# Will this change to a Trainium2 kernel pass its check?

The kernel runs 3 model parts in a row (persimmon, moonl, qwen317) on the 8 cores of one Trainium2 chip. It is written with Tile and Bass and kept as a source tree under src/, which a build step joins into one file. The check builds it, runs it in the instruction-level simulator with the race detector on, and compares the outputs with a reference. The source before the change passes.

## The change

~~~diff
--- a/src/persimmon/attention.py
+++ b/src/persimmon/attention.py
@@ -2,7 +2,7 @@
 from src.persimmon.config import HEAD, HEADS
 class View:
     prefix, heads, chunks, chunks_a_step = "p_", HEADS, 4, 1
-    fillers = {0: 4, 1: 3, 2: 3, 3: 3, 4: 2, 5: 2, 6: 1, 7: 1}
+    fillers = {0: 3, 1: 2, 2: 2, 3: 2, 4: 2, 5: 1, 6: 1}
     def __init__(self, job):
         self.job, self.mem = job, job.mem
         self.operands = [job.mem.qkT], [job.mem.v], [job.mem.wo]
--- a/src/schedule.py
+++ b/src/schedule.py
@@ -41,14 +41,15 @@
         advance(steps, 2)
         opening.all(5)
         m_plan.load_projections(job, [opening.full[5]])
+        opening.begin(5)
+        advance(steps, 1)
         opening.finish(4)
-        opening.flip(3, 5)
-        opening.begin(5)
+        opening.flip(3, 7)
         advance(steps, 2)
         opening.flip(4, 7)
         advance(steps, 1)
         opening.finish(5)
-        advance(steps, 1)
+        advance(steps, 2)
         opening.flip(5, 7)
         opening.close(7)
     return opening.own, steps
@@ -166,14 +167,14 @@
                     normed = m_middle.norm_rows(job, 0, m.ring(0, 1))
         assert next(steps, None) is None
         with job.section():
-            q_prepare.clear(job, [attention.read])
+            own, _ = m_enter.flip(job, 0, m.middle_normed, normed, "moonl_g_m", (m.banks[4], m.banks[5]))
+        x.gather(m.tokens0[:], own[:])
+        with job.section():
             job.key_marks = [None] * 8
             q_prepare.flip_keys(job, range(8), m.ring(2, 3))
-            own, _ = m_enter.flip(job, 0, m.middle_normed, normed, "moonl_g_m", (m.banks[4], m.banks[5]))
-        x.gather(m.tokens0[:], own[:])
-        with job.section():
             normed = m_middle.norm_rows(job, 1, m.ring(0, 1))
             q_prepare.flip_keys(job, range(8, 16), m.ring(2, 3))
+            q_prepare.clear(job, [attention.read])
         gate_up = m_mlp.GateUp(job)
         with job.section():
             own, _ = m_enter.flip(job, 1, m.middle_normed, normed, "moonl_g_m", (m.banks[4], m.banks[5]))
~~~

## Review

The change reorders the opening in src/schedule.py, moves q_prepare.clear and flip_keys, and lowers the fillers. What do lines 1 to 80 of src/schedule.py show about opening.flip, begin, finish and the steps advanced?

~~~text
$ cat -n src/schedule.py | sed -n '1,80p'
1	from src.common.attend import advance, finish
2	from src.moonl import attention as m_attention
3	from src.moonl import config as m_config
4	from src.moonl import enter as m_enter
5	from src.moonl import middle as m_middle
6	from src.moonl import mlp as m_mlp
7	from src.moonl import plan as m_plan
8	from src.moonl import project as m_project
9	from src.moonl import tail as m_tail
10	from src.persimmon import attention as p_attention
11	from src.persimmon import middle as p_middle
12	from src.persimmon import mlp as p_mlp
13	from src.persimmon import opening as p_opening
14	from src.persimmon import plan as p_plan
15	from src.persimmon import tail as p_tail
16	from src.qwen317 import attend as q_attend
17	from src.qwen317 import enter as q_enter
18	from src.qwen317 import finish as q_finish
19	from src.qwen317 import plan as q_plan
20	from src.qwen317 import prepare as q_prepare
21	from src.qwen317 import project as q_project
22	def numbered(m, name, numbers):
23	    return [getattr(m, f"{name}{i}") for i in numbers]
24	def sender(job):
25	    return lambda tile: getattr(job.mem, f"send{tile % 3}")
26	def persimmon_opening(job):
27	    m, x = job.mem, job.exchange
28	    with x.block([m.first0[:], m.first1[:]], sends=2):
29	        with job.section():
30	            opening = p_opening.Opening(job)
31	            opening.norm(0)
32	        x.gather(m.first0[:], m.flipped0[:])
33	        with job.section():
34	            opening.norm(1)
35	        x.gather(m.first1[:], m.flipped1[:])
36	    with job.section():
37	        opening.spread(p_plan.VECTORS + m_plan.VECTORS + q_plan.VECTORS)
38	        opening.arrange(0)
39	        opening.projections(range(5))
40	        steps = p_attention.begin(job).tiles(range(6), sender(job))
41	        advance(steps, 2)
42	        opening.all(5)
43	        m_plan.load_projections(job, [opening.full[5]])
44	        opening.finish(4)
45	        opening.flip(3, 5)
46	        opening.begin(5)
47	        advance(steps, 2)
48	        opening.flip(4, 7)
49	        advance(steps, 1)
50	        opening.finish(5)
51	        advance(steps, 1)
52	        opening.flip(5, 7)
53	        opening.close(7)
54	    return opening.own, steps
55	def persimmon_attention_up(job, own, steps):
56	    m, x = job.mem, job.exchange
57	    received = numbered(m, "recv", range(6))
58	    if True:
59	        for t in range(6):
60	            if t == 4:
61	                with job.section():
62	                    advance(steps, 1)
63	                    normed = p_middle.norm_rows(job, 0, own[0], m.ring(0, 1, 7))
64	                    p_middle.flip_half(job, 0, normed, (m.banks[0], m.banks[1]))
65	                x.gather(m.gathered0[:], m.flipped0[:])
66	            with job.section():
67	                _, rows, copies = finish(steps)
68	                job.result([rows], copies)
69	            x.scatter(received[t][:], rows[:])
70	        assert next(steps, None) is None
71	        up = p_mlp.Up(job)
72	        with job.section():
73	            up.blocks(0, range(0, 1))
74	            normed = p_middle.norm_rows(job, 1, own[1], m.ring(6, 7))
75	            up.blocks(0, range(1, 4))
76	            p_middle.flip_half(job, 1, normed, (m.banks[4], m.banks[5]))
77	        x.gather(m.gathered1[:], m.flipped1[:])
78	        with job.section():
79	            up.blocks(0, range(4, 8))
80	        with job.section():
~~~

Lines 41 to 53 show advances of 2, 2, 1 and 1 before, against 2, 1, 2, 1 and 2 after; begin(5) now precedes finish(4), and flip(3, 5) becomes flip(3, 7). Line 1 imports advance and finish from src/common/attend.py. What do its lines show about which steps yield and which banks are taken?

~~~text
$ cat -n src/common/attend.py | sed -n '1,80p'
1	from concourse import mybir
2	from src.common.arena import BF16, F32
3	from src.common.order import Ring, Slot, hold
4	from src.common.warm import keep
5	Op, Act = mybir.AluOpType, mybir.ActivationFunctionType
6	AX = mybir.AxisListType
7	def place(mem, prefix, at, phases):
8	    for i in range(2):
9	        mem.place(f"{prefix}probs{i}", (128, 768), BF16, at + 1536 * i, phases)
10	        mem.place(f"{prefix}probsT{i}", (128, 768), BF16, at + 3072 + 1536 * i, phases)
11	        mem.place(f"{prefix}mixT{i}", (128, 256), BF16, at + 6144 + 512 * i, phases)
12	    mem.place(f"{prefix}soft_room", (128, 8), F32, at + 7168, phases)
13	def advance(steps, n):
14	    for _ in range(n):
15	        assert next(steps) is None
16	def finish(steps):
17	    while (done := next(steps)) is None:
18	        pass
19	    return done
20	class Unit:
21	    def __init__(self, tile, head):
22	        self.tile, self.head, self.keys = tile, head, 128 * (tile + 1)
23	class Attention:
24	    def __init__(self, job, view):
25	        m = job.mem
26	        self.job, self.view = job, view
27	        self.score_banks = Ring([m.banks[0:2], m.banks[2:4]])
28	        self.flip_banks, self.mix_bank = m.ring(4, 5), m.banks[6]
29	        self.out_banks, self.late_banks = m.ring(7), m.ring(7, 0, 1, 2, 3)
30	        pair = lambda name: Ring([Slot(getattr(m, f"{view.prefix}{name}{i}")) for i in range(2)])
31	        self.probs, self.flips, self.mixes = pair("probs"), pair("probsT"), pair("mixT")
32	        self.room = getattr(m, f"{view.prefix}soft_room")
33	        self.rooms = Ring([self.room[:, 2 * i : 2 * i + 2] for i in range(4)])
34	        self.chunks, self.copies = [], []
35	    def tiles(self, tiles, send):
36	        units = [Unit(t, h) for t in tiles for h in range(self.view.heads)]
37	        n = len(units)
38	        for i in range(-2, n + 1):
39	            keep(self.job, self.out_banks.items[0], self.view.fillers.get(i, 0))
40	            if i + 2 < n:
41	                self.scores(units[i + 2])
42	            if 0 <= i + 1 < n:
43	                self.soften(units[i + 1])
44	            if 0 <= i < n:
45	                self.flip(units[i])
46	            if i >= 1:
47	                self.mix(units[i - 1])
48	            done = [self.output(self.out_banks) for _ in range(min(self.view.chunks_a_step, len(self.chunks)))]
49	            if i >= 1 and units[i - 1].head == self.view.heads - 1:
50	                self.collect(units[i - 1], send(units[i - 1].tile))
51	            yield done[-1] if done else None
52	        while self.chunks:
53	            yield self.output(self.late_banks)
54	    def scores(self, u):
55	        job, pe = self.job, self.job.pe
56	        u.banks = self.score_banks.next()
57	        u.pair = u.banks[0].pair
58	        job.touch(u.pair, job.mem.table16, *self.view.operands[0])
59	        hold(pe, u.banks[0].free, u.banks[1].free, *self.view.score_marks(u.tile))
60	        for start in range(0, u.keys, 512):
61	            stop = min(start + 512, u.keys)
62	            terms = self.view.score_terms(u.head, u.tile, slice(start, stop))
63	            for j, (q, k) in enumerate(terms):
64	                ends = stop < u.keys and j == len(terms) - 1
65	                pe.matmul(u.pair[:, start:stop], q, k, start=j == 0, stop=ends)
66	        u.scored = job.P.tick(pe.matmul(u.pair[:, u.keys - 128 : u.keys], job.ident, job.causal, start=False, stop=True))
67	    def soften(self, u):
68	        job = self.job
69	        u.probs, room = self.probs.next(), self.rooms.next()
70	        top, u.total = room[:, 0:1], room[:, 1:2]
71	        job.touch(u.pair, self.room, u.probs.t)
72	        u.p, s = u.probs.t[:, : u.keys], u.pair[:, : u.keys]
73	        hold(job.dve, u.scored)
74	        maxed = job.V.tick(job.dve.tensor_reduce(top, s, AX.X, Op.max, negate=True))
75	        hold(job.act, maxed, u.probs.free)
76	        u.exped = job.A.tick(job.act.activation(u.p, s, Act.Exp, bias=top, accum_out=u.total))
77	        u.banks[0].free = u.banks[1].free = u.exped
78	    def flip(self, u):
79	        job, dve, pe = self.job, self.job.dve, self.job.pe
80	        hold(dve, u.exped)
~~~

Line 13 of src/schedule.py imports src/persimmon/opening.py for all, begin, finish, flip and close. What banks and tiles do its lines show for finish(4), begin(5), flip(3, 7) and close(7)?

~~~text
$ cat -n src/persimmon/opening.py | sed -n '1,80p'
1	from src.common import norms, tables
2	from src.common.stream import Batch
3	from src.persimmon import norm_in, plan
4	from src.persimmon.qkv import project
5	from src.persimmon.rotate import Rotation, spread_rows
6	from src.persimmon.rotate import tables as turn_tables
7	class Opening:
8	    def __init__(self, job):
9	        m = self.mem = job.mem
10	        self.job = job
11	        job.touch(m.rows0, m.rows1)
12	        batches = [Batch(job, engine, f"own_rows{half}") for half, engine in enumerate((job.sp, job.act))]
13	        for j in range(3):
14	            for half, batch in enumerate(batches):
15	                plan.load_own_rows(job, half, j, batch)
16	        self.own = [[b.landed()] for b in batches]
17	        plan.load_inputs(job)
18	        tables.build(job)
19	        self.rows = Batch(job, job.act, "rows_landed")
20	        plan.load_rows(job, self.rows)
21	        job.act.preload_act_table_set("natural_log_exp_and_others")
22	        norms.constants(job)
23	        job.v_marks, job.qkT_marks = [None] * 6, [None] * 6
24	        self.rotation, self.sets, self.full, self.flipped = Rotation(job), {}, {}, {}
25	    def norm(self, half):
26	        job, m = self.job, self.mem
27	        normed = norm_in.norm_half(job, half, self.own[half])
28	        if not half:
29	            norm_in.columns(job)
30	        job.pe_ready = job.tables_ready
31	        norm_in.flip_half(job, half, normed, m.banks[4:6] if half else m.banks[6:8])
32	    def spread(self, vectors):
33	        tables.vectors(self.job, vectors)
34	        spread_rows(self.job, self.rows.landed(), self.mem.banks[2:4])
35	        turn_tables(self.job)
36	    def arrange(self, half):
37	        marks = norm_in.arrange(self.job, half)
38	        if half:
39	            plan.load_weights(self.job, marks[-2:])
40	            plan.load_bias_rows(self.job)
41	        self.flipped.update(dict.fromkeys(range(3 * half, 3 * half + 3), marks))
42	    def banks(self, t):
43	        return (self.mem.banks[7], self.mem.banks[6]) if t == 5 else (self.mem.banks[t % 3], self.mem.banks[3 + t % 3])
44	    def all(self, t):
45	        self.full[t] = project(self.job, t, self.flipped[t], *self.banks(t))
46	    def begin(self, t):
47	        self.sets[t] = self.rotation.begin(t, self.full[t], *self.banks(t))
48	    def finish(self, t):
49	        self.rotation.finish(self.sets[t])
50	    def flip(self, t, bank):
51	        self.rotation.flip(t, self.sets[t], self.mem.banks[bank])
52	    def projections(self, tiles):
53	        for t in tiles:
54	            self.all(t)
55	            if t == 1:
56	                self.arrange(1)
57	            self.begin(t)
58	            if t:
59	                self.finish(t - 1)
60	            if t > 1:
61	                self.flip(t - 2, 6 + t % 2)
62	    def close(self, bank):
63	        tables.columns(self.job, self.mem.banks[bank])
64	        self.job.result([self.mem.hT], [self.sets[5].flipped])
~~~

Line 5 of src/persimmon/opening.py imports Rotation from src/persimmon/rotate.py, for begin, finish and flip. What temporaries and PSUM banks do its lines show, and is anything shared between tile 4 and tile 5?

~~~text
$ cat -n src/persimmon/rotate.py | sed -n '1,80p'
1	from concourse import mybir
2	from src.common.norms import inverse_root
3	from src.common.order import Ring, hold
4	from src.persimmon.config import EPS, HEAD, SCALE, TILES, TURN
5	Op, Act = mybir.AluOpType, mybir.ActivationFunctionType
6	AX = mybir.AxisListType
7	PARTS = ((slice(0, TURN), slice(TURN, 2 * TURN), -1.0), (slice(TURN, 2 * TURN), slice(0, TURN), 1.0))
8	def spread_rows(job, landed, banks):
9	    m, pe = job.mem, job.pe
10	    job.touch(m.ones, m.small_rows, m.qkv_bias, m.head_gain, *(b.pair for b in banks))
11	    job.ones_ready = job.V.tick(job.dve.memset(m.ones[:], 1.0))
12	    hold(pe, job.ones_ready, landed)
13	    pe.matmul(banks[0].f32, m.ones[:1, :], m.small_rows[:, :512], start=True, stop=True)
14	    full = job.P.tick(pe.matmul(banks[1].f32[:, :384], m.ones[:1, :], m.small_rows[:, 512:], start=True, stop=True))
15	    hold(job.dve, full)
16	    banks[0].free = job.V.tick(job.dve.tensor_copy(m.qkv_bias[:, :512], banks[0].f32))
17	    hold(job.act, full)
18	    job.act.activation(m.qkv_bias[:, 512:], banks[1].f32[:, :256], Act.Copy)
19	    gains = m.head_gain[:].rearrange("p j e -> p (j e)")
20	    banks[1].free = job.A.tick(job.act.activation(gains, banks[1].f32[:, 256:384], Act.Copy))
21	    job.spread_marks = [banks[0].free, banks[1].free, landed]
22	def tables(job):
23	    m, pool, G = job.mem, job.pool, job.G
24	    job.touch(m.turn_a, m.turn_b, m.angles, m.head_gain)
25	    hold(pool, *job.spread_marks)
26	    cos, sin = m.angles[:, 0], m.angles[:, 1]
27	    for j, scale in ((0, SCALE), (1, 1.0)):
28	        every = lambda cut: m.head_gain[:, j, cut].unsqueeze(1).broadcast_to([128, TILES, cut.stop - cut.start])
29	        rest = slice(2 * TURN, HEAD)
30	        for to, other, sign in PARTS:
31	            pool.tensor_tensor(m.turn_a[:, :, j, to], cos, every(to), Op.mult)
32	            last = G.tick(pool.tensor_tensor(m.turn_b[:, :, j, to], sin, every(other), Op.mult))
33	            hold(pool, last)
34	            last = G.tick(pool.tensor_scalar(m.turn_b[:, :, j, to], m.turn_b[:, :, j, to], sign * scale, None, Op.mult))
35	        last = G.tick(pool.tensor_copy(m.turn_a[:, :, j, rest], every(rest)))
36	        if scale != 1.0:
37	            hold(pool, last)
38	            last = G.tick(pool.tensor_scalar(m.turn_a[:, :, j, :], m.turn_a[:, :, j, :], scale, None, Op.mult))
39	    job.turn_ready = last
40	class Scratch:
41	    def __init__(self, m, i):
42	        self.qk, self.turned, self.squares = (getattr(m, f"{n}{i}") for n in ("qk", "turned", "squares"))
43	        self.crossed, self.qkr, self.sums = (getattr(m, f"{n}{i}") for n in ("crossed", "qkr", "qk_sums"))
44	        self.squared = self.reduced = self.summed = self.flipped = self.ready = None
45	class Rotation:
46	    def __init__(self, job):
47	        self.job, self.sets = job, Ring([Scratch(job.mem, i) for i in range(2)])
48	    def begin(self, t, full, qk_bank, v_bank):
49	        job, m, s = self.job, self.job.mem, self.sets.next()
50	        dve, act, pool = job.dve, job.act, job.pool
51	        job.touch(m.qkv_bias, m.v, m.turn_a, m.turn_b, qk_bank.pair, v_bank.pair)
52	        job.touch(s.qk, s.turned, s.squares, s.crossed)
53	        hold(dve, full, s.squared, s.summed, *job.spread_marks)
54	        flat = s.qk[:].rearrange("p h e -> p (h e)")
55	        qk = qk_bank.free = job.V.tick(dve.tensor_tensor(flat, qk_bank.f32, m.qkv_bias[:, :512], Op.add))
56	        hold(act, qk, s.reduced)
57	        s.squared = job.A.tick(act.activation(s.squares[:], s.qk[:], Act.Square))
58	        v_bank.free = job.V.tick(dve.tensor_tensor(m.v[:, t, :], v_bank.f32[:, :256], m.qkv_bias[:, 512:], Op.add))
59	        job.v_marks[t] = v_bank.free
60	        four = lambda ap: ap.rearrange("p (j h) e -> p j h e", j=2)
61	        spread = lambda ap: ap.unsqueeze(2).broadcast_to([128, 2, 4, ap.shape[-1]])
62	        hold(pool, qk, job.turn_ready, s.ready)
63	        turned = job.G.tick(pool.tensor_tensor(four(s.turned[:]), four(s.qk[:]), spread(m.turn_a[:, t]), Op.mult))
64	        for to, other, _ in PARTS:
65	            crossed = four(s.crossed[:, :, to])
66	            last = job.G.tick(pool.tensor_tensor(crossed, four(s.qk[:, :, other]), spread(m.turn_b[:, t, :, to]), Op.mult))
67	        hold(pool, turned, last)
68	        both = s.turned[:, :, : 2 * TURN]
69	        s.summed = job.G.tick(pool.tensor_tensor(both, both, s.crossed[:], Op.add))
70	        return s
71	    def finish(self, s):
72	        job, dve = self.job, self.job.dve
73	        sums, scale = s.sums[:, :8], s.sums[:, 8:]
74	        job.touch(s.sums, s.qkr, s.squares, s.turned)
75	        hold(dve, s.squared)
76	        s.reduced = job.V.tick(dve.tensor_reduce(sums, s.squares[:], AX.X, Op.add))
77	        ready = inverse_root(job, scale, sums, 1.0 / HEAD, EPS, s.reduced)
78	        hold(dve, ready, s.summed, s.flipped)
79	        out = s.qkr[:].rearrange("p (h e) -> p h e", h=8)
80	        spread = scale.unsqueeze(2).broadcast_to([128, 8, HEAD])
~~~

Line 20 of src/schedule.py imports src/qwen317/prepare.py for flip_keys and clear. What memory do its lines write, which marks do they wait on, and does flip_keys write anything that clear should precede?

~~~text
$ cat -n src/qwen317/prepare.py | sed -n '1,80p'
1	from concourse import mybir
2	from src.common.order import hold
3	from src.qwen317.config import SCALE
4	Op = mybir.AluOpType
5	def flip_keys(job, sequences, banks):
6	    m, pe = job.mem, job.pe
7	    job.touch(m.kcache, m.table16)
8	    for pair in range(sequences.start // 2, sequences.stop // 2):
9	        bank = banks.next()
10	        job.touch(bank.pair)
11	        hold(pe, bank.free, job.kcache_marks[pair // 2])
12	        for i in range(8):
13	            src = m.kcache[:, 2 * pair + i // 4, 128 * (i % 4) : 128 * (i % 4) + 128]
14	            last = pe.transpose(bank.b16[:, 128 * i : 128 * i + 128], src, job.ident)
15	        full = job.P.tick(last)
16	        dst = m.kcache[:, 2 * pair : 2 * pair + 2, :].rearrange("p b k -> p (b k)")
17	        if pair % 2:
18	            hold(job.act, full)
19	            bank.free = job.A.tick(job.act.activation(dst, bank.b16, mybir.ActivationFunctionType.Copy))
20	        else:
21	            hold(job.dve, full)
22	            bank.free = job.V.tick(job.dve.tensor_copy(dst, bank.b16))
23	        job.key_marks[pair] = bank.free
24	def tables(job):
25	    m, pool, G = job.mem, job.pool, job.G
26	    job.touch(m.gain3, m.angles3, m.turn3)
27	    hold(pool, *job.small3_marks)
28	    for j, scale in ((0, SCALE), (1, 1.0)):
29	        for part, sign in ((0, -scale), (1, scale)):
30	            to, other = slice(64 * part, 64 * part + 64), slice(64 - 64 * part, 128 - 64 * part)
31	            a, b = m.turn3[:, 0, j, to], m.turn3[:, 1, j, to]
32	            pool.tensor_tensor(a, m.gain3[:, j, to], m.angles3[:, 0, :], Op.mult)
33	            last = G.tick(pool.tensor_tensor(b, m.gain3[:, j, other], m.angles3[:, 1, :], Op.mult))
34	            hold(pool, last)
35	            pool.tensor_scalar(a, a, scale, None, Op.mult)
36	            job.turn3_ready = G.tick(pool.tensor_scalar(b, b, sign, None, Op.mult))
37	def clear(job, after):
38	    m, pool = job.mem, job.pool
39	    job.touch(m.spread_q, m.spread_p)
40	    hold(pool, *after)
41	    pool.memset(m.spread_q[:], 0.0)
42	    job.cleared = job.G.tick(pool.memset(m.spread_p[:], 0.0))
~~~

Lines 5 to 42 of src/qwen317/prepare.py show that clear writes spread_q and spread_p on the Pool engine after attention.read, while flip_keys writes kcache. Lines 43 and 45 of src/persimmon/opening.py give tile 5 banks[7] and banks[6], while line 29 of src/common/attend.py gives banks[7] to the output. What do lines 80 to 140 of src/common/attend.py show of the flip, mix, output and collect waits?

~~~text
$ cat -n src/common/attend.py | sed -n '78,150p'
78	    def flip(self, u):
79	        job, dve, pe = self.job, self.job.dve, self.job.pe
80	        hold(dve, u.exped)
81	        inverted = job.V.tick(dve.reciprocal(u.total, u.total))
82	        hold(dve, inverted)
83	        ready = job.V.tick(dve.tensor_scalar(u.p, u.p, u.total, None, Op.mult))
84	        u.bank = self.flip_banks.next()
85	        job.touch(u.bank.pair, self.room, u.probs.t, job.mem.table16)
86	        hold(pe, ready, u.bank.free)
87	        for k in range(u.tile + 1):
88	            cut = slice(128 * k, 128 * k + 128)
89	            last = pe.transpose(u.bank.b16[:, cut], u.p[:, cut], job.ident)
90	        u.probs.free = u.turned = job.P.tick(last)
91	    def mix(self, u):
92	        job, pe, view = self.job, self.job.pe, self.view
93	        u.flips = self.flips.next()
94	        job.touch(u.flips.t, self.mix_bank.pair, u.bank.pair, *view.operands[1])
95	        hold(job.dve, u.turned, u.flips.free)
96	        u.bank.free = job.V.tick(job.dve.tensor_copy(u.flips.t[:, : u.keys], u.bank.b16[:, : u.keys]))
97	        hold(pe, u.bank.free, *view.value_marks(u.tile))
98	        if u.head == 0:
99	            hold(pe, self.mix_bank.free)
100	        rows, cols = view.mix_place(u.head)
101	        for k in range(u.tile + 1):
102	            flipped = u.flips.t[:, 128 * k : 128 * k + 128]
103	            last = pe.matmul(self.mix_bank.f32[rows, cols], view.values(u.head, k), flipped, start=k == 0, stop=k == u.tile)
104	        u.flips.free = u.mixed = job.P.tick(last)
105	    def collect(self, u, out):
106	        job, slot = self.job, self.mixes.next()
107	        job.touch(slot.t, self.mix_bank.pair)
108	        hold(job.act, u.mixed, slot.free)
109	        self.mix_bank.free = job.A.tick(job.act.activation(slot.t[:], self.mix_bank.f32[:, :256], Act.Copy))
110	        self.chunks = [(u.tile, slot, self.mix_bank.free, out, n) for n in range(self.view.chunks)]
111	    def output(self, banks):
112	        job, pe, view = self.job, self.job.pe, self.view
113	        tile, slot, mixed, out, n = self.chunks.pop(0)
114	        bank, cut = banks.next(), slice(512 * n, 512 * n + 512)
115	        job.touch(bank.pair, slot.t, out, *view.operands[2])
116	        hold(pe, mixed, bank.free, *view.out_marks)
117	        for k in range(2):
118	            last = pe.matmul(bank.f32, slot.t[:, 128 * k : 128 * k + 128], view.out_weights(k, cut), start=k == 0, stop=k == 1)
119	        slot.free = self.read = job.P.tick(last)
120	        if banks is self.late_banks and n % 2:
121	            hold(job.dve, slot.free)
122	            bank.free = job.V.tick(job.dve.tensor_copy(out[:, cut], bank.f32))
123	        else:
124	            hold(job.act, slot.free)
125	            bank.free = job.A.tick(job.act.activation(out[:, cut], bank.f32, Act.Copy))
126	        self.copies.append(bank.free)
127	        if n == view.chunks - 1:
128	            copies, self.copies = self.copies, []
129	            return tile, out, copies
~~~

Lines 47 and 49 of src/persimmon/rotate.py show two Scratch sets taken in turn, so tile 5 shares set 1 with tile 3, whose flip now follows begin(5). What do the remaining lines of finish and flip wait on and record?

~~~text
$ cat -n src/persimmon/rotate.py | sed -n '76,120p'
76	        s.reduced = job.V.tick(dve.tensor_reduce(sums, s.squares[:], AX.X, Op.add))
77	        ready = inverse_root(job, scale, sums, 1.0 / HEAD, EPS, s.reduced)
78	        hold(dve, ready, s.summed, s.flipped)
79	        out = s.qkr[:].rearrange("p (h e) -> p h e", h=8)
80	        spread = scale.unsqueeze(2).broadcast_to([128, 8, HEAD])
81	        s.ready = job.V.tick(dve.tensor_tensor(out, s.turned[:], spread, Op.mult))
82	    def flip(self, t, s, bank):
83	        job, m, pe = self.job, self.job.mem, self.job.pe
84	        job.touch(m.qkT, m.table16, bank.pair, s.qkr)
85	        hold(pe, s.ready, bank.free)
86	        for j in range(4):
87	            last = pe.transpose(bank.b16[:, 128 * j : 128 * j + 128], s.qkr[:, 128 * j : 128 * j + 128], job.ident)
88	        s.flipped = job.P.tick(last)
89	        hold(job.act, s.flipped)
90	        src = bank.b16[:, :512].rearrange("p (j i) -> p j i", j=4)
91	        bank.free = job.A.tick(job.act.activation(m.qkT[:, :, 128 * t : 128 * t + 128], src, Act.Copy))
92	        job.qkT_marks[t] = bank.free
~~~

Lines 41 and 59 of src/common/attend.py show that scores for unit i + 2 waits on view.score_marks of its tile. What do the lines of src/persimmon/attention.py show about HEADS, chunks, score_marks and the marks for v?

~~~text
$ cat -n src/persimmon/attention.py | sed -n '1,60p'
1	from src.common.attend import Attention
2	from src.persimmon.config import HEAD, HEADS
3	class View:
4	    prefix, heads, chunks, chunks_a_step = "p_", HEADS, 4, 1
5	    fillers = {0: 4, 1: 3, 2: 3, 3: 3, 4: 2, 5: 2, 6: 1, 7: 1}
6	    def __init__(self, job):
7	        self.job, self.mem = job, job.mem
8	        self.operands = [job.mem.qkT], [job.mem.v], [job.mem.wo]
9	        self.out_marks = job.wo_marks
10	    def score_marks(self, tile):
11	        return self.job.qkT_marks[: tile + 1]
12	    def score_terms(self, head, tile, keys):
13	        rows, pair = slice(HEAD * (head % 2), HEAD * (head % 2) + HEAD), head // 2
14	        qkT = self.mem.qkT
15	        return [(qkT[rows, pair, 128 * tile : 128 * tile + 128], qkT[rows, 2 + pair, keys])]
16	    def value_marks(self, tile):
17	        return self.job.v_marks[: tile + 1]
18	    def values(self, head, block):
19	        return self.mem.v[:, block, HEAD * head : HEAD * head + HEAD]
20	    def mix_place(self, head):
21	        start = HEAD * (head % 2)
22	        return slice(start, start + HEAD), slice(128 * (head // 2), 128 * (head // 2) + 128)
23	    def out_weights(self, block, cut):
24	        return self.mem.wo[:, block, cut]
25	def begin(job):
26	    return Attention(job, View(job))
~~~

Lines 46 to 51 and 111 to 119 of src/common/attend.py show that steps 4 and 5, now inside the opening, likely reach collect and output, with send0 and wo. What is HEADS, and where do the lines of src/persimmon place its tiles, at what offsets and phases?

~~~text
$ grep -rnE '^ +(put|place|mem\.place|m\.place|arena\.place)\(|HEADS ?=|HEAD, HEADS|HEADS,' src/persimmon
src/persimmon/config.py:2:HEADS, HEAD, TURN = 4, 64, 16
src/persimmon/plan.py:13:    put("first0", (128, 8, 16, 48), BF16, 0, (0, 0))
src/persimmon/plan.py:14:    put("first1", (128, 8, 16, 48), BF16, 12288, (0, 0))
src/persimmon/plan.py:15:    put("gathered0", (128, 8, 16, 48), BF16, 24576, (1, 4))
src/persimmon/plan.py:16:    put("gathered1", (128, 8, 16, 48), BF16, 36864, (1, 4))
src/persimmon/plan.py:17:    put("hT", (128, 16, 768), BF16, 24576, (0, 0))
src/persimmon/plan.py:19:        put(f"recv{i}", (128, 2048), BF16, 4096 * i, (1, 11))
src/persimmon/plan.py:20:    put("wqkv", (128, 3, 16, 256), BF16, 49152, (0, 0))
src/persimmon/plan.py:21:    put("wup", (128, 16, 1024), BF16, 73728, (0, 4))
src/persimmon/plan.py:22:    put("wdn", (128, 8, 2048), BF16, 106496, (0, 6))
src/persimmon/plan.py:23:    put("wo", (128, 2, 2048), BF16, 139264, (0, 2))
src/persimmon/plan.py:24:    put("qkT", (128, 4, 768), BF16, 147456, (1, 2))
src/persimmon/plan.py:25:    put("v", (128, 6, 256), BF16, 153600, (0, 2))
src/persimmon/plan.py:26:    put("hidT", (128, 8, 6, 128), BF16, 139264, (3, 6))
src/persimmon/plan.py:28:        put(f"qk{i}", (128, 8, 64), F32, 156672 + 2048 * i, (0, 0))
src/persimmon/plan.py:29:        put(f"turned{i}", (128, 8, 64), F32, 160768 + 2048 * i, (0, 0))
src/persimmon/plan.py:30:        put(f"squares{i}", (128, 8, 64), F32, 164864 + 2048 * i, (0, 0))
src/persimmon/plan.py:31:        put(f"crossed{i}", (128, 8, 32), F32, 168960 + 1024 * i, (0, 0))
src/persimmon/plan.py:32:        put(f"qkr{i}", (128, 512), BF16, 171008 + 1024 * i, (0, 0))
src/persimmon/plan.py:33:        put(f"qk_sums{i}", (128, 16), F32, 192256 + 64 * i, (0, 0))
src/persimmon/plan.py:34:    put("turn_a", (128, 6, 2, 64), F32, 186112, (0, 0))
src/persimmon/plan.py:35:    put("turn_b", (128, 6, 2, 32), F32, 189184, (0, 0))
src/persimmon/plan.py:36:    put("angles", (128, 2, 6, 16), BF16, 177792, (0, 0))
src/persimmon/plan.py:37:    put("head_gain", (128, 2, 64), F32, 183744, (0, 0))
src/persimmon/plan.py:38:    put("small_rows", (1, 896), BF16, 184256, (0, 0))
src/persimmon/plan.py:39:    put("norm_cols16", (128, 2, 16), BF16, 179968, (0, 0))
src/persimmon/plan.py:40:    put("norm_cols", (128, 2, 16), F32, 180032, (0, 0))
src/persimmon/plan.py:41:    put("qkv_bias", (128, 768), BF16, 190720, (0, 0))
src/persimmon/plan.py:42:    put("normed0", (48, 2048), BF16, 147456, (0, 0))
src/persimmon/plan.py:43:    put("normed1", (48, 2048), BF16, 173056, (0, 0))
src/persimmon/plan.py:44:    put("table32", (128, 560), F32, 181248, (0, 0))
src/persimmon/plan.py:45:    put("vec_rows", (128, 128), BF16, 183488, (0, 0))
src/persimmon/plan.py:46:    put("res0", (48, 2048), F32, 156672, (1, 5))
src/persimmon/plan.py:47:    put("res1", (48, 2048), F32, 164864, (1, 7))
src/persimmon/plan.py:49:        put(f"relu{i}", (128, 384), F32, 151552 + 1536 * i, (3, 4))
src/persimmon/plan.py:52:        put(f"send{i}", (128, 2048), BF16, 181248 + 4096 * i, (1, 10))
src/persimmon/plan.py:53:    put("flipped0", (128, 16, 48), BF16, 193536, (0, 4))
src/persimmon/plan.py:54:    put("flipped1", (128, 16, 48), BF16, 195072, (0, 4))
src/persimmon/plan.py:55:    put("rows0", (48, 2048), BF16, 196608, (0, 11))
src/persimmon/plan.py:56:    put("rows1", (48, 2048), BF16, 200704, (0, 11))
(50 lines in all)
~~~

Line 39 of src/common/attend.py calls keep on banks[7] with the filler count, and line 4 takes it from src/common/warm.py. Does keep wait on the bank's free mark, and does it record one?

~~~text
$ cat -n src/common/warm.py | sed -n '1,40p'
1	from src.common.order import hold
2	def keep(job, bank, n):
3	    if n:
4	        job.touch(job.mem.table16, bank.pair)
5	        hold(job.pe, job.tables_ready, bank.free)
6	        for _ in range(n):
7	            job.pe.matmul(bank.f32, job.ident, job.mem.table16[:, :512], start=True, stop=True)
~~~

src/persimmon/plan.py puts send0 at 181248 in phases (1, 10) and table32 at 181248 in phase 0, and src/common/attend.py line 125 now writes send0's first 512 columns at step 5, before close(7). What do lines of src/common/tables.py read from table32 in columns, and what does columns wait on?

~~~text
$ cat -n src/common/tables.py | sed -n '1,60p'
1	import numpy as np
2	from src.common.arena import BF16, F32
3	from src.common.order import hold
4	from src.common.stream import Batch
5	P = 128
6	OUT_OF_SIGHT = -1e30
7	SEL = 80
8	SWAP = 2 * P + 2 * SEL + 16
9	def build(job):
10	    nc, m = job.nc, job.mem
11	    table = np.zeros((P, 3 * P + 2 * SEL + 16), np.float32)
12	    table[:, :P] = np.eye(P)
13	    table[:, P : 2 * P] = np.where(np.arange(P)[:, None] >= np.arange(P)[None, :], 0.0, OUT_OF_SIGHT)
14	    table[np.arange(P), 2 * P + SEL + np.arange(P) % 16] = 1.0
15	    table[np.arange(P), SWAP + (np.arange(P) ^ 32)] = 1.0
16	    source = nc.inline_tensor(table, name="tables")
17	    job.touch(m.table32, m.table16)
18	    batch = Batch(job, job.act, "tables_landed")
19	    batch.load(m.table32[:], source[:, :])
20	    hold(job.dve, batch.landed())
21	    job.tables_ready = job.V.tick(job.dve.tensor_copy(m.table16[:], m.table32[:]))
22	    job.ident = m.table16[:, :P]
23	    job.causal = m.table16[:, P : 2 * P]
24	def adder(job, tile, rows):
25	    start = 2 * P + SEL - 16 * tile
26	    return job.mem.table16[:, start : start + rows]
27	def swap(job):
28	    return job.mem.table16[:, SWAP : SWAP + P]
29	def vectors(job, names):
30	    m, at, first = job.mem, 0, {}
31	    job.touch(m.vec_rows)
32	    batch = Batch(job, job.act, "vectors_landed")
33	    for name in names:
34	        src = job.ins[name]
35	        n = src.shape[0] // P
36	        batch.load(m.vec_rows[at : at + n, :], src.rearrange("(n p) -> n p", p=P))
37	        first[name], at = at, at + n
38	    job.vec_first, job.vec_count, job.vec_landed = first, at, batch.landed()
39	def columns(job, bank):
40	    m, n = job.mem, job.vec_count
41	    job.touch(m.vec_rows, m.vec_cols, bank.pair)
42	    hold(job.pe, job.tables_ready, job.vec_landed, bank.free)
43	    flipped = job.P.tick(job.pe.transpose(bank.b16[:, :n], m.vec_rows[:n, :], job.ident[:n, :n]))
44	    hold(job.dve, flipped)
45	    bank.free = job.cols_ready = job.V.tick(job.dve.tensor_copy(m.vec_cols[:, :n], bank.b16[:, :n]))
46	def column(job, name, k):
47	    at = job.vec_first[name] + k
48	    return job.mem.vec_cols[:, at : at + 1]
~~~

table32 closes as a hazard: src/common/tables.py line 21 is its reader, and keep waits on that tables_ready mark. Step 5 makes the Tensor Engine wait on view.out_marks, which is job.wo_marks, inside the opening. What do lines 77 to 125 of src/persimmon/plan.py show about the load of wo, its order in the stream and the marks it follows?

~~~text
$ cat -n src/persimmon/plan.py | sed -n '77,130p'
77	def load_rows(job, batch):
78	    m, ins, at = job.mem, job.ins, 0
79	    job.touch(m.small_rows, m.angles)
80	    for n in ("b_q", "b_k", "b_v", "g_qn", "g_kn"):
81	        src = ins[f"persimmon_{n}"].rearrange("(o c) -> o c", o=1)
82	        batch.load(m.small_rows[:, at : at + src.shape[1]], src)
83	        at += src.shape[1]
84	    for j, n in enumerate(("cos", "sin")):
85	        batch.load(m.angles[:, j], ins[f"persimmon_{n}"].rearrange("(t p) c -> p t c", p=128))
86	def load_weights(job, after):
87	    m, ins, load = job.mem, job.ins, job.stream.load
88	    job.touch(m.wo, m.wup, m.wdn)
89	    wo = ins["persimmon_w_o"].rearrange("(k p) c -> p k c", p=128)
90	    job.wo_marks = [load(m.wo[:, k, :], wo[:, k, :], after) for k in range(2)]
91	    wup = ins["persimmon_w_up"].rearrange("(k p) c -> p k c", p=128)
92	    job.wup_marks = [load(m.wup[:, 4 * k : 4 * k + 4, :], wup[:, 4 * k : 4 * k + 4, :]) for k in range(4)]
93	    wdn = ins["persimmon_w_down"].rearrange("(k p) c -> p k c", p=128)
94	    job.wdn_marks = [load(m.wdn[:, 2 * k : 2 * k + 2, :], wdn[:, 2 * k : 2 * k + 2, :]) for k in range(4)]
95	def load_own_rows(job, half, j, batch):
96	    rows, first = getattr(job.mem, f"rows{half}"), job.rank if batch.engine is job.sp else job.rank_on_act
97	    row = first * 16 + 128 * (3 * half + j)
98	    batch.load(rows[16 * j : 16 * j + 16, :], job.ins["persimmon_x"][bass.ds(row, 16), :])
99	def load_bias_rows(job):
100	    job.touch(job.mem.bias_rows)
101	    job.bias_row_marks = []
102	    for row, n in ((0, "b_o"), (32, "b_down")):
103	        b = job.ins[f"persimmon_{n}"].rearrange("(o c) -> o c", o=1)
104	        job.bias_row_marks.append(job.stream.load(job.mem.bias_rows[row : row + 1, :], b))
~~~

The loads of wo precede in the stream (plan.py 90), and output holds wo_marks. Does the changed kernel pass?

## Verdict

1. The opening advances 8 steps instead of 6; begin(5) precedes finish(4) and flip(3). The clear and first flip_keys follow the gather.
2. Scratch: tiles 3 and 5 share one set. begin(5) does not write qkr, and its turned write waits on s.ready (rotate.py 62). finish(5), still after flip(3), waits on s.flipped (line 78). Closed.
3. Banks 6 and 7: keep, flip and output hold bank.free (warm.py 5, rotate.py 85, attend.py 116); mix holds it at head 0 (line 99). begin(5) sets both marks before step 0. Closed.
4. Steps 4 and 5 newly reach collect and output. Step 5 emits chunk 0 of 4, so it yields None and the assertion holds. It writes send0 bytes 181248 to 182272, over table32; its DVE copy preceded tables_ready, held by keep (tables.py 21). vec_rows starts at 183488. Closed.
5. wo: loads precede in the stream (plan.py 90), and output holds wo_marks. The later result includes chunk 0's mark through self.copies. No cycle found.
6. spread_q and spread_p: clear still holds attention.read. flip_keys holds kcache_marks, and banks 2, 3 are apart from 4, 5.
7. Open: Tile's placement of the gather's wait, not read; the flip's section ends without that wait, so a cycle is unlikely. This weighs most; likely outcome: pass.

Forecast: passes.

## The check

~~~text
tile_stack_persimmon_moonl_qwen317.py: 39 modules, 1831 lines
Relative error of output 0 in the simulator: 3.856e-03
Relative error of output 1 in the simulator: 5.331e-03
Relative error of output 2 in the simulator: 5.075e-03
1 passed
~~~

## What the pass rests on

The check passed with errors of 3.856e-03, 5.331e-03 and 5.075e-03. The lines already read leave bank 7 as the most crowded place: project, begin(5), keep, flip(3, 7) and output share it. Does the kernel still pass when begin(5) no longer records its Vector Engine read of bank 7 for the next writer?

Line 55 of src/persimmon/rotate.py records in bank 7's free mark that the Vector Engine has read tile 5's query and key sums. In the changed order keep of step 0 and then flip(3, 7) write that bank, and both hold this mark; flip(3, 7) also follows the transposes of step 0, which hold a later Vector Engine mark (src/common/attend.py lines 83 and 86). Without the record for tile 5 both writers hold the older Scalar Engine mark of flip(1, 7), so the filler matmuls, next on the Tensor Engine after project(5) apart from section or load work, likely overwrite bank 7 while the Vector Engine reads it: a data race between them.

~~~diff
--- a/src/persimmon/rotate.py
+++ b/src/persimmon/rotate.py
@@ -52,7 +52,9 @@
         job.touch(s.qk, s.turned, s.squares, s.crossed)
         hold(dve, full, s.squared, s.summed, *job.spread_marks)
         flat = s.qk[:].rearrange("p h e -> p (h e)")
-        qk = qk_bank.free = job.V.tick(dve.tensor_tensor(flat, qk_bank.f32, m.qkv_bias[:, :512], Op.add))
+        qk = job.V.tick(dve.tensor_tensor(flat, qk_bank.f32, m.qkv_bias[:, :512], Op.add))
+        if t != 5:
+            qk_bank.free = qk
         hold(act, qk, s.reduced)
         s.squared = job.A.tick(act.activation(s.squares[:], s.qk[:], Act.Square))
         v_bank.free = job.V.tick(dve.tensor_tensor(m.v[:, t, :], v_bank.f32[:, :256], m.qkv_bias[:, 512:], Op.add))
~~~

Data race: the race detector should report a RaceCondition on the PSUM pair of banks 6 and 7 (pair3) between a filler matmul of keep on the Tensor Engine and the tensor_tensor of begin(5) on the Vector Engine.

~~~text
tile_stack_persimmon_moonl_qwen317.py: 39 modules, 1833 lines
E   concourse.bass_interp.WorkerRaceCondition: Worker process crashed during simulation: 1 (exit code 1), 2 (exit code 1), 3 (exit code 1), 4 (exit code 1), 5 (exit code 1), 6 (exit code 1), 7 (exit code 1), 8 (exit code 1)
E   Worker 1 raised bass_rust.PsumBankConflict: PSUM bank conflict (core 0): DVE READ(pair3) and the earlier PE WRITE(pair3) both use PSUM bank 7, partitions 0-31, and nothing orders them: the earlier instruction is PE instruction #245 and engine DVE is only synchronized with PE instructions through #242. Two engines may not access one 2048-byte PSUM bank within the same 32-partition quadrant at the same time, reads included and whether or not their bytes overlap (here partitions 0-127 on PE and 0-127 on DVE): the bank is one single-ported RAM per partition and the hardware does not arbitrate. On trn2 the NEFF runs to completion and NRT reports TRAINIUM_NC_ERROR_TYPE_PSUM_COLLISION (NRT_EXEC_COMPLETED_WITH_ERR, code 1004), a colliding read can return corrupted data and a colliding Activation or DVE write is mostly dropped; measured for every pairing of a PE write, an Activation read or write and a DVE read or write in one block, clean across quadrants and across banks. Order the two with a semaphore wait, or put them on different banks. (neuron-cc's scheduler fences such pairs, in a 
E   Prior Instruction I-1081 :  PE Matmult out=[dt.float32@pair3_set+512:[[1024, 128], [1, 512]]] in=[dt.bfloat16@timed_kernel/table16_164_set:[[560, 128], [1, 512]], dt.bfloat16@timed_kernel/table16_164_set:[[560, 128], [1, 128]]] start_tensor_calc=True stop_tensor_calc=True tile_size=(128, 128) tile_position=(0, 0)  layer=timed_kernel
E   Current Instruction I-1063 : DVE TensorTensor wait:S[rows_landed]>=112 out=[dt.float32@timed_kernel/qk1_122_set:[[512, 128], [1, 512]]] in=[dt.float32@pair3_set+512:[[1024, 128], [1, 512]], dt.bfloat16@timed_kernel/qkv_bias_135_set:[[768, 128], [1, 512]]] op=AluOpType.add  update:S[dve_count]++1 layer=timed_kernel
E   Prior WRITE AP: PhysicalAccessPattern(ap=[[1024, 128], [1, 512]], offset=512, dtype=dt.float32, dynamic_ap_info=None, memref='pair3', memsetref='pair3_set', shape_register=None, bass_ap=None)
E   Current READ AP: PhysicalAccessPattern(ap=[[1024, 128], [1, 512]], offset=512, dtype=dt.float32, dynamic_ap_info=None, memref='pair3', memsetref='pair3_set', shape_register=None, bass_ap=None)
E   Prior Instruction Traceback:
E     File "test_sim_stack_persimmon_moonl_qwen317.py", line 1161, in test_tile_stack_persimmon_moonl_qwen317
E       _rtest()
E     File "test_sim_stack_persimmon_moonl_qwen317.py", line 867, in test_tile_stack_persimmon_moonl_qwen317
E       _ret = tile_stack_persimmon_moonl_qwen317_kernel(tc, ins, outs)
E     File "src/main.py:9, in tile_stack_persimmon_moonl_qwen317_kernel
E       schedule__run(common_job__Job(tc, ins, outs))
E     File "src/schedule.py:245, in schedule__run
E       own, steps = schedule__persimmon_opening(job)
E     File "src/schedule.py:45, in schedule__persimmon_opening
E       common_attend__advance(steps, 1)
E     File "src/common/attend.py:15, in common_attend__advance
E       assert next(steps) is None
E     File "src/common/attend.py:39, in tiles
E       common_warm__keep(self.job, self.out_banks.items[0], self.view.fillers.get(i, 0))
E     File "src/common/warm.py:7, in common_warm__keep
E       job.pe.matmul(bank.f32, job.ident, job.mem.table16[:, :512], start=True, stop=True)
E   Current Instruction Traceback:
E     File "test_sim_stack_persimmon_moonl_qwen317.py", line 1161, in test_tile_stack_persimmon_moonl_qwen317
E       _rtest()
E     File "test_sim_stack_persimmon_moonl_qwen317.py", line 867, in test_tile_stack_persimmon_moonl_qwen317
E       _ret = tile_stack_persimmon_moonl_qwen317_kernel(tc, ins, outs)
E     File "src/main.py:9, in tile_stack_persimmon_moonl_qwen317_kernel
E       schedule__run(common_job__Job(tc, ins, outs))
E     File "src/schedule.py:245, in schedule__run
E       own, steps = schedule__persimmon_opening(job)
E     File "src/schedule.py:44, in schedule__persimmon_opening
E       opening.begin(5)
E     File "src/persimmon/opening.py:47, in begin
E       self.sets[t] = self.rotation.begin(t, self.full[t], *self.banks(t))
E     File "src/persimmon/rotate.py:55, in begin
E       qk = job.V.tick(dve.tensor_tensor(flat, qk_bank.f32, m.qkv_bias[:, :512], persimmon_rotate__Op.add))
E   (The other workers' errors are in this exception's `raised`, and on stderr.)
1 failed
~~~

## Why

In src/persimmon/rotate.py, line 55 stores the dve_count mark of begin(5)'s Vector Engine read in bank 7's free mark; keep (src/common/warm.py, line 5) makes the Tensor Engine hold that mark before its step 0 fillers write bank 7. With the record removed for tile 5, worker 1 raised PsumBankConflict, under WorkerRaceCondition: a filler matmul and that read, the pair the try had forecast, were unordered on bank 7. The old order also had begin(5) before step 0, and the record is no part of the change. The runs do not isolate flip(3, 7), the earlier output to send0, the lowered fillers or the moved clear.

With begin(5) before step 0, the check passed while its read of bank 7 was recorded in the mark keep holds, and failed when that record was removed.

Read before the verdict: src/schedule.py:1-80, src/common/attend.py:1-80, src/persimmon/opening.py:1-80, src/persimmon/rotate.py:1-80, src/qwen317/prepare.py:1-80, src/common/attend.py:78-150, src/persimmon/rotate.py:76-120, src/persimmon/attention.py:1-60, src/common/warm.py:1-40, src/common/tables.py:1-60, src/persimmon/plan.py:77-130.
